# Will this change to a Trainium2 kernel pass its check?

The kernel runs 3 model parts in a row (pe, gru, lumina) on the 8 cores of one Trainium2 chip. It is written with Tile and Bass and kept as a source tree under src/, which a build step joins into one file. The check builds it, runs it in the instruction-level simulator with the race detector on, and compares the outputs with a reference. The source before the change passes.

## The change

~~~diff
--- a/src/common/stream.py
+++ b/src/common/stream.py
@@ -5,17 +5,24 @@
         self.sems = [tc.alloc_semaphore(f"stream_{i}") for i in range(LANES)]
         self.count = 0
         self.at = {}
-    def push(self, key, out, in_, free=()):
+    def push(self, key, out, in_, free=(), most=LANES):
         i, lane = self.count, self.count % LANES
-        if i >= LANES:
-            self.sp.e.wait_ge(self.sems[lane], 16 * (i // LANES))
+        if i >= most:
+            self.arrived(self.sp, i - most)
         for line, mark in free:
             self.sp.after(line, mark)
         self.sp.e.dma_start(out=out, in_=in_).then_inc(self.sems[lane], 16)
         self.at[key] = i
         self.count += 1
+    def pieces(self, key, parts, free=(), most=LANES):
+        for i, (out, in_) in enumerate(parts):
+            self.push((key, i), out, in_, free, most)
+        self.at[key] = self.count - 1, len(parts)
     def wait(self, line, key):
-        i = self.at[key]
+        last, count = self.at[key] if isinstance(self.at[key], tuple) else (self.at[key], 1)
+        for i in range(max(last - count + 1, last - LANES + 1), last + 1):
+            self.arrived(line, i)
+    def arrived(self, line, i):
         lane, value = i % LANES, 16 * (i // LANES + 1)
         name = f"stream_{lane}"
         if line.seen.get(name, 0) < value:
--- a/src/gru/state.py
+++ b/src/gru/state.py
@@ -6,21 +6,21 @@
 def columns(matrix, parity, groups=slice(0, GROUPS)):
     return matrix.rearrange("p (j two b) -> p j two b", j=GROUPS, two=2)[:, groups, parity]
 def turn_part(k, part, matrix, parity, first, last):
-    nc, sb = k.nc, k.sb
+    nc, rhs = k.nc, columns(matrix, parity)
     flags = dict(start=first, stop=last, skip_group_check=True)
-    a, b = sb.bank(BANK_A)[:, 0 : GROUPS * SEQ], sb.bank(BANK_B)[:, 0 : 2 * SEQ]
-    head = k.pe.mark(nc.tensor.matmul(a, lhsT=part[:, 0:P], rhs=columns(matrix, parity), **flags))
-    for odd in range(2):
-        inst = nc.tensor.matmul(b[64 * odd : 64 * odd + 64], lhsT=part[:, P:EACH], rhs=columns(matrix, parity, slice(odd, GROUPS, 2)), **flags)
-    return head, k.pe.mark(inst)
+    a, b = (k.sb.bank(bank)[:, 0 : GROUPS * SEQ] for bank in (BANK_A, BANK_B))
+    head = k.pe.mark(nc.tensor.matmul(a, lhsT=part[:, 0:P], rhs=rhs, **flags))
+    return head, k.pe.mark(nc.tensor.matmul(b, lhsT=part[:, EACH - P : EACH], rhs=rhs, **flags))
 def keep_turned(k, g, s, marks):
     nc, sb = k.nc, k.sb
     at = SEQ * (s % 2)
     dst = sb.g_hT[:, :, s, at : at + SEQ]
+    a, b = (sb.bank(bank)[:, 0 : GROUPS * SEQ].rearrange("p (j b) -> p j b", b=SEQ) for bank in (BANK_A, BANK_B))
     k.act.after(k.pe, marks[0])
-    g.heads[s] = k.act.mark(nc.scalar.copy(dst[:, 0:4], sb.bank(BANK_A)[:, 0 : GROUPS * SEQ].rearrange("p (j b) -> p j b", b=SEQ)))
+    g.heads[s] = k.act.mark(nc.scalar.copy(dst[:, 0:4], a))
     k.dve.after(k.pe, marks[1])
-    g.tails[s] = k.dve.mark(nc.vector.tensor_copy(dst[:, 4:6], sb.bank(BANK_B)[:, 0 : 2 * SEQ].rearrange("p (c b) -> p c b", b=SEQ)))
+    nc.vector.tensor_copy(dst[0:64, 4:6], b[64:128, 0:GROUPS:2])
+    g.tails[s] = k.dve.mark(nc.vector.tensor_copy(dst[64:128, 4:6], b[64:128, 1:GROUPS:2]))
 def first(k, g, small, blank):
     small.done(k.dve)
     small.done(k.pe)
@@ -30,17 +30,21 @@
     keep_turned(k, g, 0, turn_part(k, k.sb.g_hb, k.sb.k_ident, 0, True, True))
 def blank(k):
     return k.pool.chain(k.nc.gpsimd.memset(k.sb.g_hT[:, :, :, :], 0.0))
-def turn(k, g, s, zh, new):
+def turn(k, g, s, zh, new, between):
     sb, parity = k.sb, (s - 1) % 2
-    k.pe.after(k.act, zh)
+    k.pe.after(k.dve, zh)
     turn_part(k, sb.g_zhb, sb.k_ident, parity, True, False)
     k.pe.after(k.dve, new)
-    keep_turned(k, g, s, turn_part(k, sb.g_nub, sb.k_minus[:, :], parity, False, True))
+    marks = turn_part(k, sb.g_nub, sb.k_minus[:, :], parity, False, True)
+    between()
+    keep_turned(k, g, s, marks)
+def old(k, out):
+    return k.nc.vector.tensor_mul(out, k.sb.g_z[:, :], k.sb.g_h[:, :])
+def minus_new(k, out):
+    return k.nc.vector.scalar_tensor_tensor(out=out, in0=k.sb.g_z[:, :], scalar=1.0, in1=k.sb.g_n[:, :], op0=ALU.subtract, op1=ALU.mult)
 def keep(k, g, s):
     nc, sb = k.nc, k.sb
     g.read[s] = k.dve.chain(minus_new(k, sb.g_nu[:, :]))
     k.dve.chain(nc.vector.tensor_sub(sb.g_hs[:, :], sb.g_zh[:, :], sb.g_nu[:, :]))
     g.state[s] = k.dve.mark(nc.vector.stream_shuffle(sb.g_h[:, :], sb.g_hs[:, :], SWAP))
-def minus_new(k, out):
-    return k.nc.vector.scalar_tensor_tensor(out=out, in0=k.sb.g_z[:, :], scalar=1.0, in1=k.sb.g_n[:, :], op0=ALU.subtract, op1=ALU.mult)
 
--- a/src/gru/steps.py
+++ b/src/gru/steps.py
@@ -22,25 +22,25 @@
     calls = [lambda c=c: by_gate(k, sb.pe_y0[:, c, x0 : x0 + 2 * SEQ], sb.g_w_in[:, c], gates, out, c == 0, False) for c in range(KC)]
     return [*calls, lambda: by_gate(k, sb.k_ones[0:1, 0:32], sb.g_b_in[:, :], gates, out, False, True)]
 def pair_pieces(k, pair):
-    return [*input_pieces(k, pair, "r n", k.sb.bank(BANKS_RX[pair % 2])), *input_pieces(k, pair, "z", k.sb.bank(BANKS_Z[pair % 2]))]
-def of_state(k, s, gate, out, start):
+    rx, z = input_pieces(k, pair, "r n", k.sb.bank(BANKS_RX[pair % 2])), input_pieces(k, pair, "z", k.sb.bank(BANKS_Z[pair % 2]))
+    return [*rx, z[0], z[-1], *z[1:-1]]
+def of_state(k, g, s, gate, out, start):
     for c in range(KC):
+        k.pe.after(k.act if c < 4 else k.dve, (g.heads if c < 4 else g.tails)[s])
         inst = by_gate(k, k.sb.g_hT[:, c, s], k.sb.g_w_back[:, c], gate, out, start and c == 0, c == KC - 1)
     return k.pe.mark(inst)
 def products(k, g, s):
     sb, pair = k.sb, s // 2
     rx, z, h = sb.bank(BANKS_RX[pair % 2]), sb.bank(BANKS_Z[pair % 2]), sb.bank(BANK_H)
-    k.pe.after(k.act, g.heads[s])
-    k.pe.after(k.dve, g.tails[s])
     pieces = pair_pieces(k, 0) if s == 0 else []
     for call in pieces[: KC + 1]:
         call()
     for i in range(8):
         k.stream.wait(k.pe, f"g_w_back{i}")
-    marks = [of_state(k, s, "r", rx, False), of_state(k, s, "n", h, s % 2 == 0)]
+    marks = [of_state(k, g, s, "r", rx, False), of_state(k, g, s, "n", h, s % 2 == 0)]
     for call in pieces[KC + 1 :]:
         call()
-    return [*marks, of_state(k, s, "z", z, False)]
+    return [*marks, of_state(k, g, s, "z", z, False)]
 def gates(k, g, s, marks):
     nc, sb = k.nc, k.sb
     rx, z, h = sb.bank(BANKS_RX[s // 2 % 2]), sb.bank(BANKS_Z[s // 2 % 2]), sb.bank(BANK_H)
@@ -57,11 +57,11 @@
     tanh = k.act.mark(nc.scalar.activation(out=sb.g_n[:, :], in_=sb.g_t[:, :], func=ACT.Tanh))
     k.dve.after(k.act, sig_z)
     k.dve.after(k.dve, g.state[s - 1])
-    k.act.after(k.dve, k.dve.mark(nc.vector.tensor_mul(sb.g_zh[:, :], sb.g_z[:, :], sb.g_h[:, :])))
-    zh = k.act.mark(nc.scalar.copy(sb.g_zhb[:, :], sb.g_zh[:, :]))
+    zh = k.dve.mark(state.old(k, sb.g_zhb[:, :]))
     k.dve.after(k.act, tanh)
     return zh, k.dve.mark(state.minus_new(k, sb.g_nub[:, :]))
 def run(k, g, y_last, between):
+    sb = k.sb
     for i in range(2):
         k.stream.wait(k.pe, f"g_w_in{i}")
     k.pe.after(k.dve, y_last)
@@ -77,7 +77,7 @@
             warm(k, BANK_SPARE, 3 if s + 1 < STEPS else 5)
         if s < len(between):
             between[s]()
-        state.turn(k, g, s + 1, zh, new)
+        state.turn(k, g, s + 1, zh, new, lambda: state.old(k, sb.g_zh[:, :]))
         for call in pieces[ahead : ahead + behind]:
             call()
         pieces = pieces[ahead + behind :]
--- a/src/lumina/layer.py
+++ b/src/lumina/layer.py
@@ -3,9 +3,8 @@
     for key, out, in_ in load.projection_weights(k):
         k.stream.push(key, out, in_, [(k.pe, k.up_done[7])])
 def prefetch_late(k):
-    k.sp.after(k.pe, k.pe.n)
-    for key, out, in_ in load.mlp_weights(k):
-        k.stream.push(key, out, in_, [(k.pe, k.down_done)])
+    for key, pieces in load.mlp_weights(k):
+        k.stream.pieces(key, pieces, [(k.pe, k.down_done)], 3)
 class Angles:
     def __init__(self, k):
         self.batch, self.mark = enter.load_angles(k), None
--- a/src/lumina/load.py
+++ b/src/lumina/load.py
@@ -13,10 +13,13 @@
     parts = ((sb.l_w_mod1, 768, 256), (sb.l_w_mod0, 0, 640), (sb.l_w_mod2, 640, 128), (sb.l_w_mod3, 1024, 128))
     return [(f"l_mod{i}", dst[:, :, :], src[:, :, at : at + n]) for i, (dst, at, n) in enumerate(parts)]
 def mlp_weights(k):
-    sb = k.sb
-    return [(n, dst, rows(k, src)) for n, dst, src in (
-        ("l_gate", sb.l_w_gate[:, :, :], "lumina_w_gate"), ("l_up", sb.l_w_up[:, :, :], "lumina_w_up"), ("l_down", sb.l_w_down[:, :, :], "lumina_w_down"),
-    )]
+    sb, out = k.sb, []
+    for key, dst, name in (("l_gate", sb.l_w_gate, "lumina_w_gate"), ("l_up", sb.l_w_up, "lumina_w_up")):
+        src = rows(k, name)
+        out.append((key, [(dst[:, c], src[:, c]) for c in range(src.shape[1])]))
+    src = rows(k, "lumina_w_down")
+    out.append(("l_down", [(sb.l_w_down[:, c, at : at + 512], src[:, c, at : at + 512]) for c in range(src.shape[1]) for at in range(0, 1536, 512)]))
+    return out
 def angles(k, batch):
     for i, name in enumerate(("lumina_cos", "lumina_sin")):
         batch.load(k.nc.gpsimd, k.sb.l_angn[:, i], k.ins[name][:, :].rearrange("(t p) d -> p t d", p=128))
~~~

## Review

The change touches the stream queue, the GRU step order and the Lumina weight loads. Which files make up src/, and where do they lie?

~~~text
$ wc -l src/*
    1 src/NAME
  206 src/build.py
   34 src/common/arena.py
   59 src/common/banks.py
   33 src/common/consts.py
   26 src/common/exchange.py
   29 src/common/lines.py
    7 src/common/names.py
   65 src/common/norm.py
   22 src/common/results.py
   40 src/common/rope.py
   14 src/common/sections.py
   52 src/common/softmax.py
    1 src/common/stages.py
   23 src/common/stream.py
    6 src/common/tables.py
   57 src/common/vectors.py
    4 src/common/warm.py
    5 src/gru/config.py
   27 src/gru/layer.py
   18 src/gru/load.py
   27 src/gru/output.py
   24 src/gru/plan.py
   45 src/gru/state.py
   87 src/gru/steps.py
   47 src/lumina/attention.py
   11 src/lumina/config.py
   69 src/lumina/enter.py
   19 src/lumina/layer.py
   22 src/lumina/load.py
   55 src/lumina/mlp.py
   43 src/lumina/mod.py
   42 src/lumina/output.py
   69 src/lumina/plan.py
   62 src/lumina/project.py
   29 src/lumina/reduce.py
   35 src/main.py
  102 src/pe/attention.py
   11 src/pe/config.py
   55 src/pe/first.py
   64 src/pe/layer.py
   32 src/pe/load.py
   60 src/pe/mlp.py
   42 src/pe/norm.py
   48 src/pe/output.py
   45 src/pe/plan.py
   81 src/pe/project.py
   49 src/schedule.py
 2004 total
~~~

The listing shows 50 or so small files; the change touches src/common/stream.py, src/gru/state.py, src/gru/steps.py, src/lumina/layer.py and src/lumina/load.py. What do the step order and the engine marks in src/gru/steps.py look like before the change?

~~~text
$ cat -n src/gru/steps.py | sed -n '1,80p'
1	from src.common import banks
2	from src.common.names import ACT
3	from src.common.warm import warm
4	from src.gru import state
5	from src.gru.config import EACH, FIRST_BLOCK, GROUPS, KC, SEQ, STEPS
6	BANKS_RX, BANKS_Z, BANK_H, BANK_SPARE = banks.of("gate_rx"), banks.of("gate_z"), banks.of("gate_h"), banks.of("warm_gru")
7	GATES = {"r": slice(0, 1), "z": slice(1, 2), "n": slice(2, 3), "r n": slice(0, 3, 2)}
8	FILL = ((5, 1), (7, 1))
9	class Steps:
10	    def __init__(self):
11	        self.heads, self.tails, self.state, self.read, self.added = {}, {}, {}, {}, {}
12	def by_gate(k, lhs, rows, gates, out, start, stop):
13	    cols = GATES[gates]
14	    n = EACH * len(range(3)[cols])
15	    gate = rows.rearrange("p (g n) -> p g n", g=3)
16	    for j in range(GROUPS):
17	        rhs = gate[:, cols, EACH * j : EACH * (j + 1)]
18	        inst = k.nc.tensor.matmul(out[32 * j : 32 * j + 32, 0:n], lhsT=lhs, rhs=rhs, start=start, stop=stop, skip_group_check=True)
19	    return inst
20	def input_pieces(k, pair, gates, out):
21	    sb, x0 = k.sb, SEQ * (FIRST_BLOCK + 2 * pair)
22	    calls = [lambda c=c: by_gate(k, sb.pe_y0[:, c, x0 : x0 + 2 * SEQ], sb.g_w_in[:, c], gates, out, c == 0, False) for c in range(KC)]
23	    return [*calls, lambda: by_gate(k, sb.k_ones[0:1, 0:32], sb.g_b_in[:, :], gates, out, False, True)]
24	def pair_pieces(k, pair):
25	    return [*input_pieces(k, pair, "r n", k.sb.bank(BANKS_RX[pair % 2])), *input_pieces(k, pair, "z", k.sb.bank(BANKS_Z[pair % 2]))]
26	def of_state(k, s, gate, out, start):
27	    for c in range(KC):
28	        inst = by_gate(k, k.sb.g_hT[:, c, s], k.sb.g_w_back[:, c], gate, out, start and c == 0, c == KC - 1)
29	    return k.pe.mark(inst)
30	def products(k, g, s):
31	    sb, pair = k.sb, s // 2
32	    rx, z, h = sb.bank(BANKS_RX[pair % 2]), sb.bank(BANKS_Z[pair % 2]), sb.bank(BANK_H)
33	    k.pe.after(k.act, g.heads[s])
34	    k.pe.after(k.dve, g.tails[s])
35	    pieces = pair_pieces(k, 0) if s == 0 else []
36	    for call in pieces[: KC + 1]:
37	        call()
38	    for i in range(8):
39	        k.stream.wait(k.pe, f"g_w_back{i}")
40	    marks = [of_state(k, s, "r", rx, False), of_state(k, s, "n", h, s % 2 == 0)]
41	    for call in pieces[KC + 1 :]:
42	        call()
43	    return [*marks, of_state(k, s, "z", z, False)]
44	def gates(k, g, s, marks):
45	    nc, sb = k.nc, k.sb
46	    rx, z, h = sb.bank(BANKS_RX[s // 2 % 2]), sb.bank(BANKS_Z[s // 2 % 2]), sb.bank(BANK_H)
47	    k.act.after(k.pe, marks[0])
48	    sig_r = k.act.mark(nc.scalar.activation(out=sb.g_r[:, :], in_=rx[:, 0:EACH], func=ACT.Sigmoid))
49	    k.dve.after(k.act, sig_r)
50	    k.dve.after(k.pe, marks[1])
51	    k.dve.chain(nc.vector.tensor_mul(sb.g_t[:, :], sb.g_r[:, :], h[:, 0:EACH]))
52	    g.added[s] = k.dve.mark(nc.vector.tensor_add(sb.g_t[:, :], sb.g_t[:, :], rx[:, EACH : 2 * EACH]))
53	    k.act.after(k.pe, marks[2])
54	    k.act.after(k.dve, g.read.get(s - 1))
55	    sig_z = k.act.mark(nc.scalar.activation(out=sb.g_z[:, :], in_=z[:, 0:EACH], func=ACT.Sigmoid))
56	    k.act.after(k.dve, g.added[s])
57	    tanh = k.act.mark(nc.scalar.activation(out=sb.g_n[:, :], in_=sb.g_t[:, :], func=ACT.Tanh))
58	    k.dve.after(k.act, sig_z)
59	    k.dve.after(k.dve, g.state[s - 1])
60	    k.act.after(k.dve, k.dve.mark(nc.vector.tensor_mul(sb.g_zh[:, :], sb.g_z[:, :], sb.g_h[:, :])))
61	    zh = k.act.mark(nc.scalar.copy(sb.g_zhb[:, :], sb.g_zh[:, :]))
62	    k.dve.after(k.act, tanh)
63	    return zh, k.dve.mark(state.minus_new(k, sb.g_nub[:, :]))
64	def run(k, g, y_last, between):
65	    for i in range(2):
66	        k.stream.wait(k.pe, f"g_w_in{i}")
67	    k.pe.after(k.dve, y_last)
68	    pieces = []
69	    for s in range(STEPS):
70	        zh, new = gates(k, g, s, products(k, g, s))
71	        if s % 2 == 0 and s + 2 < STEPS:
72	            pieces = pair_pieces(k, s // 2 + 1)
73	        ahead, behind = FILL[s % 2]
74	        for call in pieces[:ahead]:
75	            call()
76	        if not pieces:
77	            warm(k, BANK_SPARE, 3 if s + 1 < STEPS else 5)
78	        if s < len(between):
79	            between[s]()
80	        state.turn(k, g, s + 1, zh, new)
~~~

The lines show that the order on the activation engine before the change put the copy into g_zhb after the DVE product g_zh; the FILL splits and the bank choice are in view too. How does src/gru/state.py turn and keep the state, and what do its banks and slices look like before the change?

~~~text
$ cat -n src/gru/state.py | sed -n '1,45p'
1	from src.common import banks
2	from src.common.names import ALU, P
3	from src.gru.config import EACH, GROUPS, SEQ
4	BANK_A, BANK_B = banks.of("state")
5	SWAP = [(i + 16) % 32 for i in range(32)]
6	def columns(matrix, parity, groups=slice(0, GROUPS)):
7	    return matrix.rearrange("p (j two b) -> p j two b", j=GROUPS, two=2)[:, groups, parity]
8	def turn_part(k, part, matrix, parity, first, last):
9	    nc, sb = k.nc, k.sb
10	    flags = dict(start=first, stop=last, skip_group_check=True)
11	    a, b = sb.bank(BANK_A)[:, 0 : GROUPS * SEQ], sb.bank(BANK_B)[:, 0 : 2 * SEQ]
12	    head = k.pe.mark(nc.tensor.matmul(a, lhsT=part[:, 0:P], rhs=columns(matrix, parity), **flags))
13	    for odd in range(2):
14	        inst = nc.tensor.matmul(b[64 * odd : 64 * odd + 64], lhsT=part[:, P:EACH], rhs=columns(matrix, parity, slice(odd, GROUPS, 2)), **flags)
15	    return head, k.pe.mark(inst)
16	def keep_turned(k, g, s, marks):
17	    nc, sb = k.nc, k.sb
18	    at = SEQ * (s % 2)
19	    dst = sb.g_hT[:, :, s, at : at + SEQ]
20	    k.act.after(k.pe, marks[0])
21	    g.heads[s] = k.act.mark(nc.scalar.copy(dst[:, 0:4], sb.bank(BANK_A)[:, 0 : GROUPS * SEQ].rearrange("p (j b) -> p j b", b=SEQ)))
22	    k.dve.after(k.pe, marks[1])
23	    g.tails[s] = k.dve.mark(nc.vector.tensor_copy(dst[:, 4:6], sb.bank(BANK_B)[:, 0 : 2 * SEQ].rearrange("p (c b) -> p c b", b=SEQ)))
24	def first(k, g, small, blank):
25	    small.done(k.dve)
26	    small.done(k.pe)
27	    g.state[-1] = k.dve.mark(k.nc.vector.tensor_copy(k.sb.g_h[:, :], k.sb.g_hb[:, :]))
28	    k.act.after(k.pool, blank)
29	    k.dve.after(k.pool, blank)
30	    keep_turned(k, g, 0, turn_part(k, k.sb.g_hb, k.sb.k_ident, 0, True, True))
31	def blank(k):
32	    return k.pool.chain(k.nc.gpsimd.memset(k.sb.g_hT[:, :, :, :], 0.0))
33	def turn(k, g, s, zh, new):
34	    sb, parity = k.sb, (s - 1) % 2
35	    k.pe.after(k.act, zh)
36	    turn_part(k, sb.g_zhb, sb.k_ident, parity, True, False)
37	    k.pe.after(k.dve, new)
38	    keep_turned(k, g, s, turn_part(k, sb.g_nub, sb.k_minus[:, :], parity, False, True))
39	def keep(k, g, s):
40	    nc, sb = k.nc, k.sb
41	    g.read[s] = k.dve.chain(minus_new(k, sb.g_nu[:, :]))
42	    k.dve.chain(nc.vector.tensor_sub(sb.g_hs[:, :], sb.g_zh[:, :], sb.g_nu[:, :]))
43	    g.state[s] = k.dve.mark(nc.vector.stream_shuffle(sb.g_h[:, :], sb.g_hs[:, :], SWAP))
44	def minus_new(k, out):
45	    return k.nc.vector.scalar_tensor_tensor(out=out, in0=k.sb.g_z[:, :], scalar=1.0, in1=k.sb.g_n[:, :], op0=ALU.subtract, op1=ALU.mult)
~~~

The state file shows marks and waits. Hazards to look at in the change: lane reuse when most is below LANES, memory of the MLP weights after the dropped wait on k.pe.n, unmarked DVE instructions, bank sharing of BANK_B. How does src/common/stream.py count lanes and waits before the change?

~~~text
$ cat -n src/common/stream.py | sed -n '1,23p'
1	LANES = 6
2	class Stream:
3	    def __init__(self, tc, sp):
4	        self.sp = sp
5	        self.sems = [tc.alloc_semaphore(f"stream_{i}") for i in range(LANES)]
6	        self.count = 0
7	        self.at = {}
8	    def push(self, key, out, in_, free=()):
9	        i, lane = self.count, self.count % LANES
10	        if i >= LANES:
11	            self.sp.e.wait_ge(self.sems[lane], 16 * (i // LANES))
12	        for line, mark in free:
13	            self.sp.after(line, mark)
14	        self.sp.e.dma_start(out=out, in_=in_).then_inc(self.sems[lane], 16)
15	        self.at[key] = i
16	        self.count += 1
17	    def wait(self, line, key):
18	        i = self.at[key]
19	        lane, value = i % LANES, 16 * (i // LANES + 1)
20	        name = f"stream_{lane}"
21	        if line.seen.get(name, 0) < value:
22	            line.e.wait_ge(self.sems[lane], value)
23	            line.seen[name] = value
~~~

Where does src/lumina/plan.py place the tiles l_w_gate, l_w_up and l_w_down, and beside or over what?

~~~text
$ cat -n src/lumina/plan.py | sed -n '1,69p'
1	from src.common.names import BF, F32, P
2	from src.pe.plan import A0
3	W0 = 68608
4	V0 = 4096
5	L0, L1 = A0, A0 + 29184 + 18048
6	ROWS = (
7	    ("l_w_qkv", W0, (P, 12, 576), BF, "down", "l_qkv"),
8	    ("l_w_o", W0 + 13824, (P, 2, 1536), BF, "down", "l_wo"),
9	    ("l_w_mod0", A0 + 29184, (P, 12, 640), BF, "wo", "wo"),
10	    ("l_w_mod3", A0 + 44544, (P, 12, 128), BF, "wo", "wo"),
11	    ("l_w_mod1", 4096, (P, 12, 256), BF, "att", "wo"),
12	    ("l_w_mod2", A0 + 20736, (P, 12, 128), BF, "wo", "wo"),
13	    ("l_w_gate", W0 + 47616, (P, 12, 512), BF, "gru", "l_ff"),
14	    ("l_w_up", W0 + 59904, (P, 12, 512), BF, "gru", "l_ff"),
15	    ("l_w_down", W0 + 72192, (P, 4, 1536), BF, "gru", "l_down"),
16	    ("l_silu", 3264, (P, 12), BF, "start", "wo"),
17	    ("l_modown", 3296, (P, 9), F32, "start", "gru"),
18	    ("l_mod", 3360, (P, 8, 9), F32, "start", "end"),
19	    ("l_g1", 3648, (P, 12), F32, "start", "end"),
20	    ("l_g2", 3712, (P, 12), F32, "start", "end"),
21	    ("l_th", 3776, (P, 12), F32, "start", "gru"),
22	    ("l_c0", 3872, (P, 12), F32, "start", "gru"),
23	    ("l_n", L0, (P, 768), BF, "l_in", "l_in"),
24	    ("l_nT", L0 + 1536, (P, 6, 32), BF, "l_in", "l_in"),
25	    ("l_nall", L0 + 7680, (P, 8, 6, 32), BF, "up", "l_in"),
26	    ("l_xT", L1, (P, 6, 32), BF, "l_in", "l_wo"),
27	    ("l_angx", W0 + 84480, (P, 8, 2, 32, 2), BF, "gru", "l_in"),
28	    ("l_angn", W0 + 86528, (P, 2, 2, 32), BF, "gru", "l_in"),
29	    ("l_cosT", W0 + 86784, (P, 256), BF, "gru", "l_qkv"),
30	    ("l_sinT", W0 + 87296, (P, 256), BF, "gru", "l_qkv"),
31	    ("l_recv", V0, (P, 8, 384), BF, "l_in", "l_down"),
32	    ("l_h2all", V0 + 6144, (P, 8, 12, 32), BF, "l_in", "l_ff"),
33	    ("l_hT", V0 + 12288, (P, 12, 256), BF, "l_in", "l_qkv"),
34	    ("l_sq", V0 + 18432, (P, 3, 256), BF, "l_qkv", "l_qkv"),
35	    ("l_rs", V0 + 19968, (P, 3, 256), F32, "l_qkv", "l_qkv"),
36	    ("l_ln", V0 + 23040, (P, 3, 256), F32, "l_qkv", "l_qkv"),
37	    ("l_qg", V0 + 26112, (P, 3, 256), BF, "l_qkv", "l_qkv"),
38	    ("l_t1", V0 + 27648, (P, 3, 256), BF, "l_qkv", "l_qkv"),
39	    ("l_t2", V0 + 29184, (P, 3, 256), BF, "l_qkv", "l_qkv"),
40	    ("l_qa", V0 + 30720, (P, 3, 256), BF, "l_in", "l_att"),
41	    ("l_ka", V0 + 32256, (P, 3, 256), BF, "l_in", "l_att"),
42	    ("l_va", V0 + 33792, (P, 2, 3, 128), BF, "l_in", "l_att"),
43	    ("l_PT", V0 + 35328, (P, 3, 2, 256), BF, "l_att", "l_att"),
44	    ("l_lnr", V0 + 38400, (P, 2, 256), F32, "l_att", "l_att"),
45	    ("l_rl", V0 + 40448, (P, 2, 256), F32, "l_att", "l_att"),
46	    ("l_m2", V0 + 42496, (P, 6), BF, "l_att", "l_att"),
47	    ("l_mix", V0 + 42528, (P, 2, 256), BF, "l_att", "l_wo"),
48	    ("l_send", V0 + 43552, (P, 8, 12, 32), BF, "l_wo", "l_down"),
49	    ("l_x2", V0 + 18432, (P, 12, 32), F32, "l_wo", "l_down"),
50	    ("l_x2b", V0 + 19968, (P, 12, 32), BF, "l_wo", "l_wo"),
51	    ("l_c", V0 + 20736, (P, 12, 32), F32, "l_wo", "l_wo"),
52	    ("l_sq2", V0 + 22272, (P, 12, 32), BF, "l_wo", "l_wo"),
53	    ("l_rstd", V0 + 23040, (P, 2, 32), F32, "l_wo", "l_wo"),
54	    ("l_h2", V0 + 23296, (P, 12, 32), BF, "l_wo", "l_wo"),
55	    ("l_hid", V0 + 24064, (P, 4, 256), BF, "l_ff", "l_down"),
56	    ("l_sg", V0 + 26112, (P, 2, 256), F32, "l_ff", "l_ff"),
57	    ("l_c2", V0 + 28160, (P, 12, 32), F32, "l_down", "l_down"),
58	    ("l_y", V0 + 29696, (P, 12, 32), BF, "l_down", "end"),
59	    ("l_yn", V0 + 30464, (32, 1536), BF, "l_down", "end"),
60	)
61	PROJECT_USE = (
62	    "k_mats", "k_eps", "v_cols", "pe_y0", "pe_y0n", "g_w_o", "g_hT", "g_b_o", "g_y1", "l_angn", "l_angx", "l_cosT", "l_sinT", "l_mod", "l_g1",
63	    "l_g2", "l_nall", "l_hT", "l_w_qkv", "l_sq", "l_ln", "l_rs", "l_qg", "l_t1", "l_t2", "l_qa", "l_ka", "l_va",
64	)
65	HEADS_USE = ("k_mats", "k_minus", "l_qa", "l_ka", "l_va", "l_m2", "l_PT", "l_lnr", "l_rl", "l_mix", "l_w_o", "l_send", "l_recv")
66	MIDDLE_USE = ("k_mats", "k_eps", "l_mod", "l_g2", "l_recv", "l_x2", "l_xT", "l_x2b", "l_c", "l_sq2", "l_rstd", "l_h2", "l_h2all")
67	TAIL_USE = (
68	    "k_mats", "l_mod", "l_recv", "l_x2", "l_h2all", "l_w_gate", "l_w_up", "l_w_down", "l_sg", "l_hid", "l_send", "l_c2", "l_y", "l_yn",
69	)
~~~

LANES is 6; line 11 of stream.py waits for push i minus 6, and the MLP tiles lie at W0+47616, W0+59904 and W0+72192 up to W0+84480, with phase gru to l_ff or l_down. Which PE tiles does src/pe/plan.py put at those bytes, and until which phase?

~~~text
$ cat -n src/pe/plan.py | sed -n '1,45p'
1	from src.common.names import BF, F32, P
2	W_QKV, W_O, W_UP, W_DN, A0 = 4096, 10240, 26624, 92160, 157696
3	X_TILES = W_DN + 45056
4	DN_HEAD = 16
5	ROWS = (
6	    ("w_qkv", W_QKV, (P, 3, 8, P), BF, "start", "qkv"),
7	    ("w_o", W_O, (P, 8, 1024), BF, "start", "wo"),
8	    ("w_up", W_UP, (P, 8, 8, 512), BF, "start", "up"),
9	    ("w_dn", W_DN, (P, DN_HEAD, 1024), BF, "start", "down"),
10	    ("w_dn_tail", W_DN + DN_HEAD * 2048, (P, 32 - DN_HEAD, 1024), BF, "att", "down"),
11	    ("pe_x", X_TILES, (P, 10, 1024), BF, "start", "qkv"),
12	    ("pe_hT", A0, (P, 8, 1280), BF, "start", "qkv"),
13	    ("pe_hn", W_DN + 32768, (P, 4, 1024), BF, "start", "qkv"),
14	    ("pe_qb", A0 + 24576, (P, 2, 512), BF, "start", "qkv"),
15	    ("pe_t1", A0 + 26624, (P, 2, 512), BF, "start", "qkv"),
16	    ("pe_t2", W_DN + 40960, (P, 2, 512), BF, "start", "qkv"),
17	    ("pe_cvb", A0 + 28672, (P, P), F32, "start", "qkv"),
18	    ("pe_qa", A0 + 29184, (P, 2, 1280), BF, "start", "att"),
19	    ("pe_ka", A0 + 34304, (P, 2, 1280), BF, "start", "att"),
20	    ("pe_va", A0 + 39424, (P, 10, 256), BF, "start", "att"),
21	    ("pe_cosT", A0 + 44544, (P, 1280), BF, "start", "qkv"),
22	    ("pe_sinT", A0 + 47104, (P, 1280), BF, "start", "qkv"),
23	    ("pe_mixall", A0 + 49664, (P, 8, 160), BF, "start", "wo"),
24	    ("v_bqkv", A0 + 53504, (1, 3, P), BF, "start", "qkv"),
25	    ("pe_angn", A0 + 52224, (P, 2, 10, 32), BF, "start", "qkv"),
26	    ("pe_angx", W_DN + 43008, (P, 8, 2, 32, 2), BF, "start", "qkv"),
27	    ("pe_PT0", A0, (P, 10, 512), BF, "att", "att"),
28	    ("pe_PT1", A0 + 10240, (P, 10, 512), BF, "att", "att"),
29	    ("pe_m2", A0 + 20480, (P, 2, 4, 2), F32, "att", "att"),
30	    ("pe_m1", A0 + 20608, (P, 2, 4), BF, "att", "att"),
31	    ("pe_ln", A0 + 20672, (P, 512), F32, "att", "att"),
32	    ("pe_rl", A0 + 22720, (P, 512), F32, "att", "att"),
33	    ("pe_mix", A0 + 24768, (P, 8, 160), BF, "att", "wo"),
34	    ("pe_xo", A0 + 44544, (P, 2, 1024), BF, "att", "att"),
35	    ("pe_xT", A0 + 52224, (P, 8, 160), BF, "att", "wo"),
36	    ("pe_x2", A0, (P, 8, 160), F32, "wo", "down"),
37	    ("pe_x2b", A0 + 5120, (P, 8, 160), BF, "wo", "wo"),
38	    ("pe_c", A0 + 7680, (P, 8, 160), F32, "wo", "wo"),
39	    ("pe_sq", A0 + 12800, (P, 8, 160), BF, "wo", "wo"),
40	    ("pe_h2", A0 + 15360, (P, 8, 160), BF, "wo", "up"),
41	    ("pe_rstd", A0 + 17920, (P, 2, 160), F32, "wo", "wo"),
42	    ("pe_hid", A0 + 29184, (P, 32, 160), BF, "up", "down"),
43	    ("pe_y0", A0 + 19200, (P, 8, 160), BF, "down", "l_in"),
44	    ("pe_y0n", A0 + 21760, (P, 2, 1024), BF, "down", "l_qkv"),
45	)
~~~

Which GRU tiles does src/gru/plan.py put near W0+47616 to W0+84480, and what are the types and sizes of g_zhb, g_zh, g_hT?

~~~text
$ cat -n src/gru/plan.py | sed -n '1,24p'
1	from src.common.names import BF, F32, P
2	from src.pe.plan import A0, W_DN
3	W0 = 4096
4	G0 = A0 + 29184 + 10240
5	ROWS = (
6	    ("g_w_in", W0, (P, 6, 2304), BF, "down", "gru"),
7	    ("g_w_back", W0 + 27648, (P, 6, 2304), BF, "down", "gru"),
8	    ("g_w_o", W0 + 55296, (P, 6, 768), BF, "down", "l_wo"),
9	    ("g_h", G0, (P, 192), F32, "down", "gru"),
10	    ("g_hs", G0 + 768, (P, 192), F32, "gru", "gru"),
11	    ("g_hb", G0 + 1536, (P, 192), BF, "down", "gru"),
12	    ("g_hT", G0 + 1920, (P, 6, 7, 32), BF, "down", "l_wo"),
13	    ("g_zh", G0 + 4608, (P, 192), F32, "gru", "gru"),
14	    ("g_nu", G0 + 5376, (P, 192), F32, "gru", "gru"),
15	    ("g_zhb", G0 + 6144, (P, 192), BF, "gru", "gru"),
16	    ("g_nub", G0 + 6528, (P, 192), BF, "gru", "gru"),
17	    ("g_b_in", G0 + 6912, (1, 2304), BF, "down", "gru"),
18	    ("g_b_o", G0 + 11520, (1, 768), BF, "down", "l_wo"),
19	    ("g_r", A0 + 25856, (P, 192), F32, "gru", "gru"),
20	    ("g_z", A0 + 26624, (P, 192), F32, "gru", "gru"),
21	    ("g_n", A0 + 27392, (P, 192), F32, "gru", "gru"),
22	    ("g_t", A0 + 28160, (P, 192), F32, "gru", "gru"),
23	    ("g_y1", W_DN + 16384, (P, 2, 768), BF, "gru", "l_wo"),
24	)
~~~

How many pieces and keys does src/lumina/load.py produce for the projection weights, which are the last pushes before the MLP weights?

~~~text
$ cat -n src/lumina/load.py | sed -n '1,22p'
1	def rows(k, name):
2	    return k.ins[name][:, :].rearrange("(k p) n -> p k n", p=128)
3	def projection_weights(k):
4	    ins, sb = k.ins, k.sb
5	    q, key, v = rows(k, "lumina_w_q"), rows(k, "lumina_w_k"), rows(k, "lumina_w_v")
6	    parts = ((0, q[:, :, 0:128]), (128, key[:, :, 0:128]), (256, q[:, :, 128:192]), (320, key[:, :, 128:192]), (384, v))
7	    loads = [(f"l_qkv{i}", sb.l_w_qkv[:, :, at : at + src.shape[2]], src) for i, (at, src) in enumerate(parts)]
8	    loads.append(("l_w_o0", sb.l_w_o[:, 0], ins["lumina_w_o"][0:128, :]))
9	    loads.append(("l_w_o1", sb.l_w_o[0:64, 1], ins["lumina_w_o"][128:192, :]))
10	    return loads
11	def mod_weights(k):
12	    sb, src = k.sb, rows(k, "lumina_w_mod")
13	    parts = ((sb.l_w_mod1, 768, 256), (sb.l_w_mod0, 0, 640), (sb.l_w_mod2, 640, 128), (sb.l_w_mod3, 1024, 128))
14	    return [(f"l_mod{i}", dst[:, :, :], src[:, :, at : at + n]) for i, (dst, at, n) in enumerate(parts)]
15	def mlp_weights(k):
16	    sb = k.sb
17	    return [(n, dst, rows(k, src)) for n, dst, src in (
18	        ("l_gate", sb.l_w_gate[:, :, :], "lumina_w_gate"), ("l_up", sb.l_w_up[:, :, :], "lumina_w_up"), ("l_down", sb.l_w_down[:, :, :], "lumina_w_down"),
19	    )]
20	def angles(k, batch):
21	    for i, name in enumerate(("lumina_cos", "lumina_sin")):
22	        batch.load(k.nc.gpsimd, k.sb.l_angn[:, i], k.ins[name][:, :].rearrange("(t p) d -> p t d", p=128))
~~~

How does src/common/banks.py assign BANK_A and BANK_B of the state, the gate banks and the warm bank?

~~~text
$ cat -n src/common/banks.py | sed -n '1,59p'
1	from src.common.stages import STAGES
2	ROWS = (
3	    ("tile", (0, 1), "start", "qkv", ()),
4	    ("q", (2,), "start", "qkv", ()),
5	    ("k", (3,), "start", "qkv", ()),
6	    ("pair", (4, 5), "start", "qkv", ()),
7	    ("v", (6,), "start", "qkv", ()),
8	    ("spare", (7,), "start", "qkv", ()),
9	    ("max", (0, 1, 2, 3), "qkv", "att", ("tile", "q", "k")),
10	    ("score", (4, 5), "att", "att", ()),
11	    ("out", (6, 7), "att", "att", ()),
12	    ("own", (2, 3), "wo", "wo", ()),
13	    ("wo", (0, 1, 2, 3), "wo", "wo", ("own",)),
14	    ("norm", (4, 5), "wo", "wo", ()),
15	    ("mod", (7,), "wo", "up", ()),
16	    ("warm_wo", (6,), "wo", "wo", ()),
17	    ("up", (0, 1, 2, 3, 6, 7, 4, 5), "up", "up", ("mod",)),
18	    ("down", (0, 1, 2, 3), "down", "down", ()),
19	    ("rows0", (4, 7), "gru_out", "gru_out", ()),
20	    ("gate_rx", (0, 1), "gru", "gru", ()),
21	    ("gate_z", (2, 3), "gru", "gru", ()),
22	    ("gate_h", (4,), "gru", "gru", ()),
23	    ("state", (5, 6), "down", "gru", ()),
24	    ("warm_gru", (7,), "gru", "gru", ()),
25	    ("rows1_late", (0, 1), "gru_out", "gru_out", ()),
26	    ("turn_x", (5,), "gru_out", "l_in", ()),
27	    ("turn_n", (6, 0), "gru_out", "l_in", ("rows1_late",)),
28	    ("angles", (7,), "l_in", "l_in", ()),
29	    ("pack", (0, 1, 2), "l_qkv", "l_qkv", ()),
30	    ("mean", (3, 4, 5), "l_qkv", "l_qkv", ()),
31	    ("rows1_early", (3, 4), "l_qkv", "l_qkv", ("mean",)),
32	    ("l_v", (6, 7), "l_qkv", "l_qkv", ()),
33	    ("l_score", (0, 1, 2), "l_att", "l_att", ()),
34	    ("l_max", (3, 4, 5), "l_att", "l_att", ()),
35	    ("l_out", (3, 4, 5), "l_att", "l_att", ("l_max",)),
36	    ("l_row", (6, 7), "l_att", "l_att", ()),
37	    ("warm_att", (7,), "l_att", "l_att", ("l_row",)),
38	    ("part", (0, 1, 2, 6), "l_wo", "l_wo", ()),
39	    ("sum", (7, 0), "l_wo", "l_wo", ("part",)),
40	    ("l_norm", (3, 4), "l_wo", "l_wo", ()),
41	    ("warm_wo2", (5,), "l_wo", "l_wo", ()),
42	    ("gate", (0, 2), "l_ff", "l_ff", ()),
43	    ("gated", (1, 6), "l_ff", "l_ff", ()),
44	    ("part2", (3, 4, 5, 7), "l_down", "l_down", ()),
45	    ("sum2", (0, 6), "l_down", "l_down", ()),
46	    ("rows2", (1, 2), "l_down", "l_down", ()),
47	)
48	def checked(rows):
49	    stage, table = STAGES.index, {}
50	    for i, (name, banks, first, last, _) in enumerate(rows):
51	        for other, others, a, b, _ in rows[:i]:
52	            meet = stage(first) <= stage(b) and stage(a) <= stage(last) and set(banks) & set(others)
53	            assert not meet or other in rows[i][4], (other, name)
54	        table[name] = banks
55	    return table
56	TABLE = checked(ROWS)
57	def of(name):
58	    banks = TABLE[name]
59	    return banks[0] if len(banks) == 1 else banks
~~~

Banks 5 and 6 belong to state alone from down to gru. The last seven earlier pushes are l_qkv0 to l_qkv4, l_w_o0, l_w_o1, so l_gate piece 0 would wait on l_qkv4 while its lane last served l_qkv1. Which pages describe whether DMAs of one queue complete in order?

~~~text
$ grep -rnE '(in.order|FIFO|out of order|same queue|per.queue).*(DMA|queue|dma)|(DMA|queue|dma).*(in.order|FIFO|out of order|same queue)|semaphore race|[Ss]emaphore.*race|race.*semaphore' docs
(library or docs, not printed)
~~~

Which marks do the readers of the down banks and of w_dn make in src/pe/mlp.py, and where does down_done stand among them?

~~~text
$ cat -n src/pe/mlp.py | sed -n '1,60p'
1	from src.common import banks, vectors
2	from src.common.names import ACT, ALU, P
3	from src.pe.config import HIDDEN, KC, OWN
4	from src.pe.plan import DN_HEAD
5	HC = HIDDEN // P
6	BANKS, BANKS_DOWN, BANKS_ROWS = banks.of("up"), banks.of("down"), banks.of("rows0")
7	def up(k, ready, busy):
8	    nc, sb = k.nc, k.sb
9	    act = {}
10	    for line, mark in ready:
11	        k.pe.after(line, mark)
12	    for j in range(HC):
13	        ps = sb.bank(BANKS[j % 8])[:, 0:OWN]
14	        if j % 4 == 0:
15	            k.stream.wait(k.pe, f"w_up{j // 4}")
16	        k.pe.after(k.act, act.get(j - 8))
17	        k.pe.after(k.dve, busy[1] if BANKS[j % 8] == busy[0] else None)
18	        for c in range(KC):
19	            inst = nc.tensor.matmul(ps, lhsT=sb.w_up[:, j // 4, c, (j % 4) * P : (j % 4 + 1) * P], rhs=sb.pe_h2[:, c], start=(c == 0), stop=(c == KC - 1))
20	        k.act.after(k.pe, k.pe.mark(inst))
21	        act[j] = k.act.mark(nc.scalar.activation(out=sb.pe_hid[:, j], in_=ps, func=ACT.Gelu_apprx_tanh, bias=vectors.col(k, "pe_b_up", j), scale=1.0))
22	        if j % 4 == 3:
23	            k.up_done[j // 4] = k.pe.n
24	    bias = sb.v_bdls[:, :].unsqueeze(2).broadcast_to([P, KC, OWN])
25	    k.dve.after(*ready[0])
26	    return act, k.dve.mark(nc.vector.tensor_tensor(out=sb.pe_x2[:, :, :], in0=sb.pe_x2[:, :, :], in1=bias, op=ALU.add))
27	def down(k, act, x2_mark, follow):
28	    nc, sb = k.nc, k.sb
29	    y = {}
30	    for m in range(KC):
31	        ps = sb.bank(BANKS_DOWN[m % 4])[:, 0:OWN]
32	        k.pe.after(k.act, act[24 + m % 4])
33	        k.pe.after(k.dve, y.get(m - 4))
34	        for j in range(HC):
35	            if m == 0:
36	                k.pe.after(k.act, act[j])
37	                if j % 4 == 0:
38	                    k.stream.wait(k.pe, f"w_dn{j // 4}")
39	            w = sb.w_dn[:, j] if j < DN_HEAD else sb.w_dn_tail[:, j - DN_HEAD]
40	            inst = nc.tensor.matmul(ps, lhsT=w[:, m * P : (m + 1) * P], rhs=sb.pe_hid[:, j], start=(j == 0), stop=(j == HC - 1))
41	        k.dve.after(k.pe, k.pe.mark(inst))
42	        k.dve.after(k.dve, x2_mark)
43	        y[m] = k.dve.mark(
44	            nc.vector.scalar_tensor_tensor(out=sb.pe_y0[:, m], in0=ps, scalar=vectors.col(k, "pe_ls_m", m), in1=sb.pe_x2[:, m], op0=ALU.mult, op1=ALU.add)
45	        )
46	        follow(m, y[m])
47	    k.down_done = k.pe.n
48	    return y
49	def rows(k, y):
50	    nc, sb = k.nc, k.sb
51	    a, b = sb.bank_bf(BANKS_ROWS[0]), sb.bank_bf(BANKS_ROWS[1])[0:32]
52	    for m in range(KC):
53	        k.pe.after(k.dve, y[m])
54	        nc.tensor.transpose(a[:, m * P : (m + 1) * P], sb.pe_y0[:, m, 0:P], sb.k_ident[:, :])
55	        inst = nc.tensor.transpose(b[:, m * P : (m + 1) * P], sb.pe_y0[:, m, P:OWN], sb.k_ident[:, :])
56	    turned = k.pe.mark(inst)
57	    k.act.after(k.pe, turned)
58	    k.dve.after(k.pe, turned)
59	    wide = k.act.mark(nc.scalar.copy(sb.pe_y0n[:, 0], a))
60	    return wide, k.dve.mark(nc.vector.tensor_copy(sb.pe_y0n[0:32, 1], b))
~~~

The search pointed to docs/trainium-docs/engines/05-dma-engines.md lines 131 and 425; line 425 says that a single queue of a single SDMA engine begins its descriptors in sequence, yet the completion of a later one does not guarantee that an earlier one has finished writing. What do lines 126 to 160 say of the order of increments on the SP rings?

~~~text
$ cat -n docs/trainium-docs/engines/05-dma-engines.md | sed -n '126,160p'
(library or docs, not printed)
~~~

Line 131 of the DMA page says the semaphore increment lands after every earlier write of that SDMA engine, so the completion of l_qkv4 likely also proves l_qkv1 to l_qkv3, where these ran on the same SDMA engines. Open remains whether unmarked DVE writes are counted. What does the check say?

## Verdict

1. The change splits the MLP loads into pieces with at most 3 pending, drops the wait on k.pe.n (layer.py 6), forms g_zhb on DVE, and widens the BANK_B matmul.
2. Lanes: stream.py 11 waited for push i-6. Piece 0 now waits for l_qkv4 (load.py 7 to 9), while its lane last served l_qkv1. This weighs most. Page 05 line 131 says an increment lands after every earlier write of that SDMA engine, so l_qkv4 complete on 16 rings likely proves l_qkv1 to l_qkv3. From piece 3 on, push i-6 was already waited for as the i-3 of an earlier piece.
3. Memory: the tiles (lumina/plan.py 13 to 15) lie over w_dn and w_dn_tail. mlp.py 40, 41 and 47 put down_done behind their last matmul; the GRU tiles in gru/plan.py lie elsewhere.
4. Later waits for heads and tails: the input pieces at step 0 have y_last (steps.py 67) for the down banks 0 to 3; the r product waits for both before n writes bank 4.
5. g_zhb: the DVE overwrite follows marks[1], which is behind the PE read in the turn. Banks 5 and 6 belong to state alone from down to gru (banks.py 23).
6. Values: columns 64 to 191 transposed put the last 64 in partitions 64 to 127; the two copies keep the groups. g_z and g_n stay guarded by g.read (steps.py 54).
7. Open: the first tail copy and g_zh carry no mark; the later marks on the in-order DVE likely prove them.

Forecast: passes.

## The check

~~~text
tile_stack_pe_gru_lumina.py: 46 modules, 1858 lines
Relative error of output 0 in the simulator: 2.944e-03
Relative error of output 1 in the simulator: 4.073e-03
Relative error of output 2 in the simulator: 4.523e-03
1 passed
~~~

## What the pass rests on

The check passed with relative errors of 2.944e-03, 4.073e-03 and 4.523e-03, so the lane and unmarked-write questions did not make it fail, though the pass gives no reason for either. With the wait on k.pe.n gone, k.down_done is the wait named by the MLP pushes for their destination. Does the check fail when only that mark is taken away?

The mark k.down_done in prefetch_late makes SP wait for the last down matmul before the MLP pieces overwrite w_dn and w_dn_tail. l_w_gate starts at W0+47616 = 116224, and w_dn spans W_DN = 92160 to 157696 with its tail. Without the mark, SP knows of the PE what the earlier pushes waited for, up to up_done[7], and DMA arrivals order nothing behind the down matmuls. The DMA writes and the PE reads of mlp.py 40 should then be unordered.

~~~diff
--- a/src/lumina/layer.py
+++ b/src/lumina/layer.py
@@ -4,7 +4,7 @@
         k.stream.push(key, out, in_, [(k.pe, k.up_done[7])])
 def prefetch_late(k):
     for key, pieces in load.mlp_weights(k):
-        k.stream.pieces(key, pieces, [(k.pe, k.down_done)], 3)
+        k.stream.pieces(key, pieces, [], 3)
 class Angles:
     def __init__(self, k):
         self.batch, self.mark = enter.load_angles(k), None
~~~

The build likely succeeds and the simulator stops with a RaceCondition between a DMA write of l_w_gate, l_w_up or l_w_down on the SP queue and a PE matmul read of w_dn or w_dn_tail.

~~~text
tile_stack_pe_gru_lumina.py: 46 modules, 1858 lines
E   concourse.bass_interp.WorkerRaceCondition: Worker process crashed during simulation: 1 (exit code 1), 2 (exit code 1), 3 (exit code 1), 4 (exit code 1), 5 (exit code 1), 6 (exit code 1), 7 (exit code 1), 8 (exit code 1)
E   Worker 1 raised bass_rust.RaceCondition: Single-core race (core 0)
E   WRITE(timed_kernel/l_w_gate_179) without proper synchronization with prior op READ(timed_kernel/w_dn_119) which is PE instruction #996, but this WRITE is only synchronized with PE instructions through #983. The current op is SDMA packets on HWDGE queue of SP (qSPDynamicHW) engines 0,1,2,3,4,5,6,7,8,9,10,11,12,13,14,15 (#76 on engine 0).
E   Prior Instruction I-2204 :  PE Matmult out=[dt.float32@psum_banks_set:[[4096, 128], [1, 160]]] in=[dt.bfloat16@timed_kernel/pe_hid_152_set+1920:[[5120, 128], [1, 160]], dt.bfloat16@timed_kernel/w_dn_119_set+12288:[[16384, 128], [1, 128]]] start_tensor_calc=False stop_tensor_calc=False tile_size=(128, 128) tile_position=(0, 0)  layer=timed_kernel
E   Current Instruction I-2808 :  SP DMACopy wait:S[stream_2]>=128 out=[dt.bfloat16@timed_kernel/l_w_gate_179_set:[[6144, 128], [1, 512]]] in=[dt.bfloat16@lumina_w_gate_set:[[512, 128], [1, 512]]] queue=qSPDynamicHW mode=Copy oob_is_err=True cce_op=AluOpType.bypass single_packet=False ant_dge_precooked=True  update:S[stream_5]+=16 layer=timed_kernel
E   Prior READ AP: PhysicalAccessPattern(ap=[[16384, 128], [1, 128]], offset=12288, dtype=dt.bfloat16, dynamic_ap_info=None, memref='timed_kernel/w_dn_119', memsetref='timed_kernel/w_dn_119_set', shape_register=None, bass_ap=None)
E   Current WRITE AP: PhysicalAccessPattern(ap=[[6144, 128], [1, 512]], offset=0, dtype=dt.bfloat16, dynamic_ap_info=None, memref='timed_kernel/l_w_gate_179', memsetref='timed_kernel/l_w_gate_179_set', shape_register=None, bass_ap=None)
E   Shadow view of prior READ:1301
E   Shadow view of current WRITE:1727
E   Prior Instruction Traceback:
E     File "test_sim_stack_pe_gru_lumina.py", line 1161, in test_tile_stack_pe_gru_lumina
E       _rtest()
E     File "test_sim_stack_pe_gru_lumina.py", line 867, in test_tile_stack_pe_gru_lumina
E       _ret = tile_stack_pe_gru_lumina_kernel(tc, ins, outs)
E     File "src/main.py:35, in tile_stack_pe_gru_lumina_kernel
E       schedule__run(k)
E     File "src/schedule.py:14, in schedule__run
E       schedule__stages(k)
E     File "src/schedule.py:19, in schedule__stages
E       y, entry = pe_layer__run(k)
E     File "src/pe/layer.py:64, in pe_layer__run
E       return pe_mlp__down(k, act, x2_mark, entry.chunk), entry
E     File "src/pe/mlp.py:40, in pe_mlp__down
E       inst = nc.tensor.matmul(ps, lhsT=w[:, m * common_names__P : (m + 1) * common_names__P], rhs=sb.pe_hid[:, j], start=(j == 0), stop=(j == pe_mlp__HC - 1))
E   Current Instruction Traceback:
E     File "test_sim_stack_pe_gru_lumina.py", line 1161, in test_tile_stack_pe_gru_lumina
E       _rtest()
E     File "test_sim_stack_pe_gru_lumina.py", line 867, in test_tile_stack_pe_gru_lumina
E       _ret = tile_stack_pe_gru_lumina_kernel(tc, ins, outs)
E     File "src/main.py:35, in tile_stack_pe_gru_lumina_kernel
E       schedule__run(k)
E     File "src/schedule.py:14, in schedule__run
E       schedule__stages(k)
E     File "src/schedule.py:21, in schedule__stages
E       g, late, early = gru_layer__run(k, entry, [lambda: None, lambda: lumina_layer__prefetch_late(k)])
E     File "src/gru/layer.py:24, in gru_layer__run
E       gru_steps__run(k, g, entry.last, between)
E     File "src/gru/steps.py:79, in gru_steps__run
E       between[s]()
E     File "src/schedule.py:21, in <lambda>
...
E     File "src/common/stream.py:14, in push
E       self.sp.e.dma_start(out=out, in_=in_).then_inc(self.sems[lane], 16)
E   caused by RuntimeError: in instruction I-2808: OpDebugInfo(OpDebugInfoData { op_name: None, tensorizer_id: None, filename: Some("tile_stack_pe_gru_lumina.py"), lineno: Some(119), bass_funcname: Some("common_stream__Stream.push"), kernel_name: Some("test_tile_stack_pe_gru_lumina:timed_kernel"), 
E   (The other workers' errors are in this exception's `raised`, and on stderr.)
1 failed
~~~

## Why

In the changed src/lumina/layer.py, prefetch_late no longer waits for k.pe.n, but it still hands the mark k.down_done to the push of each MLP piece. src/pe/mlp.py sets that mark at line 47, after the last matmul that reads w_dn and w_dn_tail; l_w_gate, l_w_up and l_w_down take over part of their bytes. With the mark removed, the check stopped with a RaceCondition: the write to l_w_gate was synchronized with PE instructions through #983, while the read of w_dn was #996. The runs do not isolate the limit of 3 pending pieces, the reused stream lanes, the unmarked DVE writes or the new GRU order.

In these runs, the MLP loads over w_dn and its tail held where SP waited for the last down matmul, and the load of l_w_gate raced where that wait was taken away.

Read before the verdict: src/gru/steps.py:1-80, src/gru/state.py:1-45, src/common/stream.py:1-23, src/lumina/plan.py:1-69, src/pe/plan.py:1-45, src/gru/plan.py:1-24, src/lumina/load.py:1-22, src/common/banks.py:1-59, src/pe/mlp.py:1-60, docs/trainium-docs/engines/05-dma-engines.md:126-160.
